# Will this change to a Trainium2 kernel pass its check?

The kernel runs 3 model parts in a row (swinl, vae, smol135) on the 8 cores of one Trainium2 chip. It is written with Tile and Bass and kept as a source tree under src/, which a build step joins into one file. The check builds it, runs it in the instruction-level simulator with the race detector on, and compares the outputs with a reference. The source before the change passes.

## The change

~~~diff
--- a/src/swinl/attn.py
+++ b/src/swinl/attn.py
@@ -41,6 +41,8 @@
     jobs = [(2 * t + j, k, 256 * k + 128 * t) for k in range(3) for t in range(2)]
     jobs += [(4, k, 768 + 128 * (k % 2)) for k in ((0, 1), (2,))[j]]
     for tile, k, col in jobs:
+        if j and p == 5 and col >= 512:
+            ps, col = m.bank[7][:].bitcast(BF16), col - 512
         i = P.transpose(out=ps[:, col : col + 128], in_=s.p[:, UNITS * (p % 3) + tile, 128 * k : 128 * k + 128], identity=m.c.eye)
     i.then_inc(l.pe, 1)
 def evacuate(m, l, p, at, j, dve=False):
@@ -49,12 +51,8 @@
     if p >= 4:
         q.wait_ge(l.pe, at.pe + PE[f"O{(p - 4) // 2}"])
     q.wait_ge(l.pe, at.pe + PE[f"{'TU'[j]}{p}"])
-    cols = slice(0, (1024, 896)[j])
-    if j and p == 5:
-        if not act:
-            q.wait_ge(l.act, at.act + ACT["F5"])
-        cols = slice(0, 448) if act else slice(448, 896)
-    out, ps = s.pt[:, p % 4, j, cols], m.bank[4 + j][:].bitcast(BF16)[:, cols]
+    n, first = ((1024, 896)[j], 0) if j == 0 or p < 5 else ((512, 0) if act else (384, 512))
+    out, ps = s.pt[:, p % 4, j, first : first + n], m.bank[7 if dve else 4 + j][:].bitcast(BF16)[:, 0:n]
     if act:
         q.activation(out=out, in_=ps, func=COPY).then_inc(l.act, 1)
     else:
~~~

## Review

The diff moves columns 512 and up of the second transpose group of pair 5 from bank 5 to bank 7 and drops a wait on F5. This look asks how attn.py orders the transposes, the evacuations and the other bank uses.

~~~text
$ cat -n src/swinl/attn.py | sed -n '1,80p'
1	from src.common.api import ALU, BF16, COPY, EXP, LN, X, ds
2	from src.common.stream import landed
3	from src.swinl import plan
4	from src.swinl.config import ACT, DVE, ON_ACT, PE, UNITS
5	def unit(m, u):
6	    return m.bank[u % 4][:, 0:320]
7	def scores(m, l, u, at):
8	    s, P, p, j = m.s, m.nc.tensor, u // UNITS, u % UNITS
9	    g, t = p // 2, j // 2
10	    if j == 0:
11	        P.wait_ge(l.pool, at.pool + p + 1)
12	        P.wait_ge(l.act, at.act + ACT[f"k{g}"])
13	        if p % 2 == 0:
14	            landed(P, m.rings[0], *plan.BIAS[g])
15	    if u >= 4:
16	        P.wait_ge(l.act, at.act + ACT[f"X{u - 4}"])
17	    ps = unit(m, u)
18	    parts = ((ps, 2 * p + j % 2),) if t < 2 else ((ps[0:64], 2 * p), (ps[64:128], 2 * p + 1))
19	    for out, h in parts:
20	        n = 128 if t < 2 else 64
21	        P.matmul(out, lhsT=m.c.flip[:, 0:n], rhs=s.bias[g][:, h % 4, 256 - 128 * t : 576 - 128 * t], start=True, stop=False)
22	        i = P.matmul(out, lhsT=s.qz[:, g, h % 4, 128 * t : 128 * t + n], rhs=s.kt[:, g, :], start=False, stop=True)
23	    i.then_inc(l.pe, 1)
24	def maximum(m, l, u, at):
25	    s, V = m.s, m.nc.vector
26	    V.wait_ge(l.pe, at.pe + PE[f"S{u}"])
27	    V.tensor_reduce(out=s.mx[:, u : u + 1], in_=unit(m, u), axis=X, op=ALU.max, negate=True).then_inc(l.dve, 1)
28	def exp(m, l, u, at):
29	    s, S, p = m.s, m.nc.scalar, u // UNITS
30	    if p >= 3 and u % UNITS == 0:
31	        S.wait_ge(l.pe, at.pe + max(PE[f"T{p - 3}"], PE[f"U{p - 3}"]))
32	    S.wait_ge(l.dve, at.dve + DVE[f"M{u}"])
33	    S.activation(out=s.p[:, u % 15, 0:320], in_=unit(m, u), func=EXP, bias=s.mx[:, u : u + 1]).then_inc(l.act, 1)
34	def flip(m, l, p, at, j):
35	    s, P = m.s, m.nc.tensor
36	    P.wait_ge(l.act, at.act + ACT[f"X{UNITS * p + 4}"])
37	    before = f"{'EF'[j]}{p - 1}"
38	    if p:
39	        P.wait_ge(*((l.act, at.act + ACT[before]) if before in ACT else (l.dve, at.dve + DVE[before])))
40	    ps = m.bank[4 + j][:].bitcast(BF16)
41	    jobs = [(2 * t + j, k, 256 * k + 128 * t) for k in range(3) for t in range(2)]
42	    jobs += [(4, k, 768 + 128 * (k % 2)) for k in ((0, 1), (2,))[j]]
43	    for tile, k, col in jobs:
44	        i = P.transpose(out=ps[:, col : col + 128], in_=s.p[:, UNITS * (p % 3) + tile, 128 * k : 128 * k + 128], identity=m.c.eye)
45	    i.then_inc(l.pe, 1)
46	def evacuate(m, l, p, at, j, dve=False):
47	    s, act = m.s, j == 1 and p in ON_ACT and not dve
48	    q = m.nc.scalar if act else m.nc.vector
49	    if p >= 4:
50	        q.wait_ge(l.pe, at.pe + PE[f"O{(p - 4) // 2}"])
51	    q.wait_ge(l.pe, at.pe + PE[f"{'TU'[j]}{p}"])
52	    cols = slice(0, (1024, 896)[j])
53	    if j and p == 5:
54	        if not act:
55	            q.wait_ge(l.act, at.act + ACT["F5"])
56	        cols = slice(0, 448) if act else slice(448, 896)
57	    out, ps = s.pt[:, p % 4, j, cols], m.bank[4 + j][:].bitcast(BF16)[:, cols]
58	    if act:
59	        q.activation(out=out, in_=ps, func=COPY).then_inc(l.act, 1)
60	    else:
61	        q.tensor_copy(out, ps).then_inc(l.dve, 1)
62	def mix(m, l, g, at):
63	    s, P = m.s, m.nc.tensor
64	    for name in (f"E{2 * g}", f"E{2 * g + 1}", f"F{2 * g}", f"{'G' if g == 2 else 'F'}{2 * g + 1}", *(("v0", "v1", "v2") if g == 0 else (f"N{g - 1}",))):
65	        P.wait_ge(*((l.act, at.act + ACT[name]) if name in ACT else (l.dve, at.dve + DVE[name])))
66	    for k in range(3):
67	        for i in range(4):
68	            pt, j, h = s.pt[:, (2 * g + i // 2) % 4], i % 2, 4 * g + i
69	            c = 768 + 128 * (k % 2) + 64 * j
70	            for bank, lhs in ((6, s.v[:, k, 32 * h : 32 * h + 32]), (7, m.c.ones[:, 0:32])):
71	                out = m.bank[bank][32 * i : 32 * i + 32, :]
72	                P.matmul(out[:, 0:256], lhsT=lhs, rhs=pt[:, j, 256 * k : 256 * k + 256], start=k == 0, stop=k == 2, skip_group_check=True)
73	                last = P.matmul(out[:, 256:320], lhsT=lhs, rhs=pt[:, k // 2, c : c + 64], start=False, stop=k == 2, skip_group_check=True)
74	    last.then_inc(l.pe, 1)
75	def log(m, l, g, at):
76	    m.nc.scalar.wait_ge(l.pe, at.pe + PE[f"O{g}"])
77	    m.nc.scalar.activation(out=m.s.ln[:], in_=m.bank[7][:, 0:320], func=LN).then_inc(l.act, 1)
78	def reciprocal(m, l, g, at):
79	    s, S = m.s, m.nc.scalar
80	    S.wait_ge(l.act, at.act + ACT[f"L{g}"])
~~~

In flip the columns reach 512 only at k=2 and tile 4, so they sit last; mix writes bank 7 and log reads it. Hazards: U5 overwriting bank 7 before log 1 reads it, mix 2 or a later user overwriting it before G5, F5 and G5 counts, pt order between F5 and G5, another dve evacuation. The diff leaves the names E, F, G, T and U to be looked up in PE, ACT and DVE, imported from src/swinl/config.py on line 4 of attn.py. This look asks in which order each engine's list places them, and whether G occurs once.

~~~text
$ cat -n src/swinl/config.py | sed -n '1,80p'
1	D, WINDOW, OWN, HEADS, HEAD = 768, 320, 160, 12, 32
2	FEATS = 6
3	TILES = ((0, 128), (1, 128), (2, 64))
4	HIDDEN = 24
5	SCALE, EPS = 0.176776695, 1e-5
6	PAIRS, UNITS = 6, 5
7	PE_ORDER = (
8	    "Q0 K0 Q1 K1 S0 S1 S2 S3 S4 S5 S6 S7 T0 U0 S8 S9 Q2 S10 S11 S12 V1 U1 S13 T1 S14 S15 S16 K2 S17 U2 V0 T2 S18 V2 S19 S20 O0 "
9	    "T3 S21 U3 S22 S23 S24 O1 S25 S26 S27 S28 S29 T4 U4 T5 U5 O2"
10	).split()
11	DVE_ORDER = (
12	    "q0 q1 M0 M1 M2 M3 M4 M5 M6 M7 E0 F0 M8 M9 q2 M10 M11 M12 v1 F1 E1 M13 M14 M15 M16 M17 F2 v0 E2 M18 v2 M19 M20 E3 N0 C0 "
13	    "M21 M22 M23 M24 M25 M26 N1 C1 M27 M28 M29 E4 E5 G5 N2 C2"
14	).split()
15	ACT_ORDER = (
16	    "k0 k1 X0 X1 X2 X3 X4 X5 X6 X7 X8 X9 X10 X11 X12 X13 X14 k2 X15 X16 X17 X18 X19 X20 L0 R0 F3 X21 X22 X23 L1 R1 X24 X25 X26 "
17	    "X27 X28 X29 F4 F5 L2 R2"
18	).split()
19	PE, DVE, ACT = ({name: n + 1 for n, name in enumerate(order)} for order in (PE_ORDER, DVE_ORDER, ACT_ORDER))
20	ON_ACT = (3, 4, 5)
21	PROJECT_BANK = {"Q0": 7, "K0": 6, "Q1": 7, "K1": 6, "Q2": 7, "V1": 6, "K2": 7, "V0": 6, "V2": 7}
22	BANK_BEFORE = {"Q1": "q0", "K1": "k0", "Q2": "q1", "V1": "k1", "K2": "q2", "V0": "v1", "V2": "k2"}
~~~

The evacuation now selects bank 7 whenever dve is true, whatever the pair. This look asks where src names evacuate, flip or a dve argument, and which lines use the banks.

~~~text
$ grep -rnE 'evacuate|flip\(|dve=|bank|psum|PSUM' src
src/swinl/ln2.py:6:    ps = lambda k, c: m.bank[2 * k + c][:80, 0:384]
src/swinl/ln2.py:22:    spot = lambda f: m.bank[4 + f // 3][:].bitcast(BF16)[:, 160 * (f % 3) : 160 * (f % 3) + 160]
src/swinl/mlp.py:11:        ps, cols = m.bank[2 * k + c][:80, 0:384], slice(384 * c, 384 * c + 384)
src/swinl/mlp.py:22:        out = m.bank[6 + f // 3][:, 160 * (f % 3) : 160 * (f % 3) + 160]
src/swinl/mlp.py:30:            out = m.bank[6 + f // 3][:, 160 * (f % 3) + 80 * k : 160 * (f % 3) + 80 * k + 80]
src/swinl/mlp.py:45:        ps = m.bank[UP[u % 4]][:, 0:160]
src/swinl/front.py:7:    two = {"T": (attn.flip, 0), "U": (attn.flip, 1), "E": (attn.evacuate, 0), "F": (attn.evacuate, 1), "G": (attn.evacuate, 1, True)}
src/swinl/front.py:17:            (qkv.project if kind in "KQV" else qkv.evacuate)(m, l, name, at)
src/swinl/front.py:34:        ln1.run(m, l, pe=0, act=0, dve=3)
src/swinl/front.py:36:        at = Lanes(pe=7, act=6, dve=20, pool=2)
src/swinl/front.py:39:        at = at._replace(dve=at.dve + 1)
src/swinl/front.py:49:        done[l.act, act] = whole([c.vec[0], c.eps, s.mv, s.rs, s.ht, s.kt, s.p, s.mx, s.pt, s.ln, s.rec, *m.bank])
src/swinl/front.py:50:        done[l.pe, pe] = whole([c.tab16, c.ones, s.h, s.ht, s.wq, s.wk, s.wv, *s.bias, s.qz, s.kt, s.v, s.p, s.pt, s.xo, s.bo, c.rows[0], *m.bank])
src/swinl/front.py:51:        done[l.dve, dve] = done.get((l.dve, dve), []) + whole([c.tab16, c.tab32, c.ones, c.ones32, c.eps, c.vec[0], s.bo, c.rows1, s.x, s.h, s.st, s.mv, s.rs, s.ht, s.qt, s.v, s.bv, s.mx, s.pt, s.rec, s.mixo, *m.bank])
src/swinl/attn.py:6:    return m.bank[u % 4][:, 0:320]
src/swinl/attn.py:34:def flip(m, l, p, at, j):
src/swinl/attn.py:40:    ps = m.bank[4 + j][:].bitcast(BF16)
src/swinl/attn.py:46:def evacuate(m, l, p, at, j, dve=False):
src/swinl/attn.py:57:    out, ps = s.pt[:, p % 4, j, cols], m.bank[4 + j][:].bitcast(BF16)[:, cols]
src/swinl/attn.py:70:            for bank, lhs in ((6, s.v[:, k, 32 * h : 32 * h + 32]), (7, m.c.ones[:, 0:32])):
src/swinl/attn.py:71:                out = m.bank[bank][32 * i : 32 * i + 32, :]
src/swinl/attn.py:77:    m.nc.scalar.activation(out=m.s.ln[:], in_=m.bank[7][:, 0:320], func=LN).then_inc(l.act, 1)
src/swinl/attn.py:88:    V.tensor_tensor(out=s.mix[g][:], in0=v(m.bank[6][:, 0:320]), in1=v(s.rec[:, g % 2, :]), op=ALU.mult).then_inc(l.dve, 1)
src/swinl/back.py:11:        consts.evacuate(m, l, 1, 7)
src/swinl/back.py:16:        ln2.run(m, l, pe=1, act=0, dve=1)
src/swinl/back.py:17:        mlp.run(m, l, pe=7, act=7, dve=14)
src/swinl/back.py:18:        out.residual_out(m, l, pe=31, act=31, dve=22)
src/swinl/back.py:20:        out.stats(m, l, act=32, dve=25)
src/swinl/back.py:23:        done[l.act, 34] = whole([m.c.vec[1], m.c.eps, s.mv2, s.h2, s.rs2, s.nb2, s.h2t, s.hid, s.xr, *m.bank])
src/swinl/back.py:24:        done[l.dve, 26] = whole([m.c.vec[1], s.st2, s.mv2, s.rs2, s.nb2, s.h2, s.h2t, s.x1, s.xl, s.st1, *m.bank])
src/swinl/back.py:25:        done[l.pe, 33] = whole([m.c.rows[1], m.c.tab16, s.mixo, *s.mixr, s.wo, s.h2, s.h2t, *s.wup, *s.wdn, s.hid, s.x1, *m.bank])
src/swinl/back.py:28:    with m.tc.tile_critical(name="swinl_rows", done={(l.pe, 2): whole([s.xl, s.xr, m.c.tab16, *m.bank[:2]]), (l.dve, 1): whole([s.yo, m.bank[0]]), (l.act, 1): whole([s.yo, m.bank[1]])}):
src/swinl/qkv.py:14:    bank = m.bank[PROJECT_BANK[name]]
src/swinl/qkv.py:20:            i = P.matmul(bank[:p, 0:384], lhsT=s.ht[:, f, 128 * t : 128 * t + p], rhs=s.wv[:, f, :], start=f == 0, stop=f == FEATS - 1)
src/swinl/qkv.py:23:            i = P.matmul(bank[:, 0:320], lhsT=w[:, f, 128 * n : 128 * n + 128], rhs=s.ht[:, f, :], start=f == 0, stop=f == FEATS - 1)
src/swinl/qkv.py:25:def evacuate(m, l, name, at):
src/swinl/qkv.py:27:    bank = m.bank[PROJECT_BANK[name.upper()]]
src/swinl/qkv.py:33:        q.activation(out=s.kt[:, n, :], in_=bank[:, 0:320], func=IDENT, bias=column(m, "swinl_b_k", n)).then_inc(l.act, 1)
src/swinl/qkv.py:35:        q.tensor_scalar(out=s.qt[:, n, :], in0=bank[:, 0:320], scalar1=column(m, "swinl_b_q", n), scalar2=SCALE, op0=ALU.add, op1=ALU.mult).then_inc(l.dve, 1)
src/swinl/qkv.py:38:        q.tensor_tensor(out=s.v[:p, n, :], in0=bank[:p, 0:384], in1=s.bv[:p, :], op=ALU.add).then_inc(l.dve, 1)
(165 lines in all)
~~~

config.py lists F4 then F5 in ACT_ORDER, G5 once, and X29 after L1; G is the only entry in front.py with a third argument. But mix for g=2 names F4 and G5, not F5, so its reads of pt are a further hazard. This look asks whether front.py orders F5 before O2.

~~~text
$ cat -n src/swinl/front.py | sed -n '1,60p'
1	from src.common import consts, stream
2	from src.common.order import Lanes, whole
3	from src.swinl import attn, ln1, oproj, plan, qkv
4	from src.swinl.config import ACT, ACT_ORDER, DVE, DVE_ORDER, PAIRS, PE, PE_ORDER
5	def steps(m, l, at, second):
6	    one = {"S": attn.scores, "M": attn.maximum, "X": attn.exp, "O": attn.mix, "L": attn.log, "R": attn.reciprocal, "N": attn.divide, "C": attn.own_half}
7	    two = {"T": (attn.flip, 0), "U": (attn.flip, 1), "E": (attn.evacuate, 0), "F": (attn.evacuate, 1), "G": (attn.evacuate, 1, True)}
8	    for name in (*PE_ORDER, *DVE_ORDER, *ACT_ORDER):
9	        kind, n = name[0], int(name[1:])
10	        if name == "O2":
11	            oproj.start(m, l, at.act + ACT["X29"], second)
12	        if kind in one:
13	            one[kind](m, l, n, at)
14	        elif kind in two:
15	            two[kind][0](m, l, n, at, *two[kind][1:])
16	        else:
17	            (qkv.project if kind in "KQV" else qkv.evacuate)(m, l, name, at)
18	    for p in range(PAIRS):
19	        qkv.spread(m, l, p, at)
20	def run(m):
21	    nc, c, s, l = m.nc, m.c, m.s, m.lanes[0]
22	    done = {}
23	    with m.tc.tile_critical(name="swinl_front", done=done):
24	        first = plan.front(m)
25	        stream.send(m, m.rings[0], first)
26	        m.pid_dve = nc.vector.snap(nc.vector.partition_id())
27	        m.half_dve = nc.vector.snap(m.pid_dve % 2)
28	        pid = nc.sync.snap(nc.sync.partition_id())
29	        second = plan.back(m, pid)
30	        late = consts.late(m)
31	        nc.sync.wait_ge(l.dve, 3)
32	        stream.send(m, m.rings[0], second, len(first), late, m.latesem)
33	        consts.load(m, l)
34	        ln1.run(m, l, pe=0, act=0, dve=3)
35	        nc.scalar.preload_act_table_set("natural_log_exp_and_others")
36	        at = Lanes(pe=7, act=6, dve=20, pool=2)
37	        stream.landed(nc.vector, m.rings[0], plan.TABLES)
38	        nc.vector.tensor_copy(c.tab16[:, 128:256], c.tab32[:, 128:256]).then_inc(l.dve, 1)
39	        at = at._replace(dve=at.dve + 1)
40	        steps(m, l, at, len(first))
41	        nc.scalar.preload_act_table_set("sqrt_and_others")
42	        pe, act, dve, pool = at.pe + len(PE), at.act + len(ACT), at.dve + len(DVE), at.pool + PAIRS
43	        done |= stream.finished(m.rings[0], first + second)
44	        for g in range(3):
45	            done[l.dve, at.dve + DVE[f"N{g}"]] = [s.mix[g][:]]
46	        done[m.vecsem, 16 * len(consts.EARLY)] = [c.rows[0][:]]
47	        done[m.latesem, 16 * len(late)] = [c.rows[1][:]]
48	        done[l.pool, pool] = whole([s.qz, s.qt, s.p])
49	        done[l.act, act] = whole([c.vec[0], c.eps, s.mv, s.rs, s.ht, s.kt, s.p, s.mx, s.pt, s.ln, s.rec, *m.bank])
50	        done[l.pe, pe] = whole([c.tab16, c.ones, s.h, s.ht, s.wq, s.wk, s.wv, *s.bias, s.qz, s.kt, s.v, s.p, s.pt, s.xo, s.bo, c.rows[0], *m.bank])
51	        done[l.dve, dve] = done.get((l.dve, dve), []) + whole([c.tab16, c.tab32, c.ones, c.ones32, c.eps, c.vec[0], s.bo, c.rows1, s.x, s.h, s.st, s.mv, s.rs, s.ht, s.qt, s.v, s.bv, s.mx, s.pt, s.rec, s.mixo, *m.bank])
~~~

The listed orders put O2 last on PE, and F5 after F4 and before L2 and R2 on ACT, with mix naming only G5 for the second half of pair 5. This look asks which lines of the whole of src name F5, G5, O2 or a prefix list that could add a wait.

~~~text
$ grep -rnE 'F5|G5|O2|"F|'"'"'F'"'"'|ACT\[|DVE\[' src
src/swinl/config.py:9:    "T3 S21 U3 S22 S23 S24 O1 S25 S26 S27 S28 S29 T4 U4 T5 U5 O2"
src/swinl/config.py:13:    "M21 M22 M23 M24 M25 M26 N1 C1 M27 M28 M29 E4 E5 G5 N2 C2"
src/swinl/config.py:17:    "X27 X28 X29 F4 F5 L2 R2"
src/swinl/front.py:7:    two = {"T": (attn.flip, 0), "U": (attn.flip, 1), "E": (attn.evacuate, 0), "F": (attn.evacuate, 1), "G": (attn.evacuate, 1, True)}
src/swinl/front.py:10:        if name == "O2":
src/swinl/front.py:11:            oproj.start(m, l, at.act + ACT["X29"], second)
src/swinl/front.py:45:            done[l.dve, at.dve + DVE[f"N{g}"]] = [s.mix[g][:]]
src/swinl/attn.py:12:        P.wait_ge(l.act, at.act + ACT[f"k{g}"])
src/swinl/attn.py:16:        P.wait_ge(l.act, at.act + ACT[f"X{u - 4}"])
src/swinl/attn.py:32:    S.wait_ge(l.dve, at.dve + DVE[f"M{u}"])
src/swinl/attn.py:36:    P.wait_ge(l.act, at.act + ACT[f"X{UNITS * p + 4}"])
src/swinl/attn.py:39:        P.wait_ge(*((l.act, at.act + ACT[before]) if before in ACT else (l.dve, at.dve + DVE[before])))
src/swinl/attn.py:55:            q.wait_ge(l.act, at.act + ACT["F5"])
src/swinl/attn.py:64:    for name in (f"E{2 * g}", f"E{2 * g + 1}", f"F{2 * g}", f"{'G' if g == 2 else 'F'}{2 * g + 1}", *(("v0", "v1", "v2") if g == 0 else (f"N{g - 1}",))):
src/swinl/attn.py:65:        P.wait_ge(*((l.act, at.act + ACT[name]) if name in ACT else (l.dve, at.dve + DVE[name])))
src/swinl/attn.py:80:    S.wait_ge(l.act, at.act + ACT[f"L{g}"])
src/swinl/attn.py:82:        S.wait_ge(l.dve, at.dve + DVE["N0"])
src/swinl/attn.py:86:    V.wait_ge(l.act, at.act + ACT[f"R{g}"])
src/swinl/attn.py:91:    V.wait_ge(l.dve, at.dve + DVE[f"N{g}"])
src/swinl/qkv.py:11:        P.wait_ge(*((l.act, at.act + ACT[before]) if before in ACT else (l.dve, at.dve + DVE[before])))
src/swinl/qkv.py:44:        G.wait_ge(l.dve, at.dve + DVE[f"q{g}"])
~~~

front.py shows oproj.start called just before O2 with the count of X29; nothing in that file waits for F5, and the old F5 wait was attn.py line 55. This look asks whether oproj.start makes the PE wait for a larger ACT count.

~~~text
$ cat -n src/swinl/oproj.py | sed -n '1,50p'
1	from src.common.stream import landed
2	from src.swinl import plan
3	def spots(m):
4	    return [(k, c, m.bank[2 * k + c][:80, 0:384], slice(384 * c, 384 * c + 384)) for k in range(2) for c in range(2)]
5	def start(m, l, act, second):
6	    s, P = m.s, m.nc.tensor
7	    P.wait_ge(l.act, act)
8	    landed(P, m.rings[0], *(second + k for k in plan.RESIDUAL))
9	    for k, c, ps, cols in spots(m):
10	        P.matmul(ps, lhsT=m.c.eye[:80, :80], rhs=s.xo[:80, k, cols], start=True, stop=False)
11	        P.matmul(ps, lhsT=m.c.ones[:, 0:80], rhs=s.bo[:, cols], start=False, stop=False)
12	def run(m, l, pe):
13	    s, P = m.s, m.nc.tensor
14	    for g in range(3):
15	        for k, c, ps, cols in spots(m):
16	            P.matmul(ps, lhsT=s.mixo[:, g, 80 * k : 80 * k + 80], rhs=s.wo[:, g, cols], start=False, stop=False)
17	    for k, c, ps, cols in spots(m):
18	        for g in range(3):
19	            i = P.matmul(ps, lhsT=s.mixr[g][:, 80 * k : 80 * k + 80], rhs=s.wo[:, 3 + g, cols], start=False, stop=g == 2)
20	        i.then_inc(l.pe, 1)
~~~

This look asks which library files hold the race detector.

~~~text
$ grep -rnE 'race_detect|RaceDetect|[Dd]ata race|race condition|vector_clock' lib/concourse
(library or docs, not printed)
~~~

qkv.py also uses bank 7, for Q0, Q1, Q2, K2 and V2 in PROJECT_BANK. This look asks whether those projections end before U5 on PE and who reads their results.

~~~text
$ cat -n src/swinl/qkv.py | sed -n '1,55p'
1	from src.common.api import ALU, IDENT
2	from src.common.consts import column
3	from src.common.stream import landed
4	from src.swinl import plan
5	from src.swinl.config import ACT, BANK_BEFORE, DVE, FEATS, PE, PROJECT_BANK, SCALE, TILES
6	def project(m, l, name, at):
7	    s, P, n = m.s, m.nc.tensor, int(name[1])
8	    ring = m.rings[0]
9	    if name in BANK_BEFORE:
10	        before = BANK_BEFORE[name]
11	        P.wait_ge(*((l.act, at.act + ACT[before]) if before in ACT else (l.dve, at.dve + DVE[before])))
12	    if name in ("Q0", "K0", "V1"):
13	        landed(P, ring, *{"Q": plan.WQ, "K": plan.WK, "V": plan.WV}[name[0]])
14	    bank = m.bank[PROJECT_BANK[name]]
15	    for f in range(FEATS):
16	        if name == "Q0":
17	            P.wait_ge(l.act if f % 2 else l.dve, (at.act if f % 2 else at.dve) - 2 + f // 2)
18	        if name[0] == "V":
19	            t, p = TILES[n]
20	            i = P.matmul(bank[:p, 0:384], lhsT=s.ht[:, f, 128 * t : 128 * t + p], rhs=s.wv[:, f, :], start=f == 0, stop=f == FEATS - 1)
21	        else:
22	            w = s.wq if name[0] == "Q" else s.wk
23	            i = P.matmul(bank[:, 0:320], lhsT=w[:, f, 128 * n : 128 * n + 128], rhs=s.ht[:, f, :], start=f == 0, stop=f == FEATS - 1)
24	    i.then_inc(l.pe, 1)
25	def evacuate(m, l, name, at):
26	    s, V, S, n = m.s, m.nc.vector, m.nc.scalar, int(name[1])
27	    bank = m.bank[PROJECT_BANK[name.upper()]]
28	    q = S if name[0] == "k" else V
29	    if name == "v1":
30	        landed(q, m.rings[0], plan.BV)
31	    q.wait_ge(l.pe, at.pe + PE[name.upper()])
32	    if name[0] == "k":
33	        q.activation(out=s.kt[:, n, :], in_=bank[:, 0:320], func=IDENT, bias=column(m, "swinl_b_k", n)).then_inc(l.act, 1)
34	    elif name[0] == "q":
35	        q.tensor_scalar(out=s.qt[:, n, :], in0=bank[:, 0:320], scalar1=column(m, "swinl_b_q", n), scalar2=SCALE, op0=ALU.add, op1=ALU.mult).then_inc(l.dve, 1)
36	    else:
37	        p = TILES[n][1]
38	        q.tensor_tensor(out=s.v[:p, n, :], in0=bank[:p, 0:384], in1=s.bv[:p, :], op=ALU.add).then_inc(l.dve, 1)
39	def spread(m, l, p, at):
40	    s, G, g = m.s, m.nc.gpsimd, p // 2
41	    if p == 0:
42	        G.wait_ge(l.pool, at.pool)
43	    if p % 2 == 0:
44	        G.wait_ge(l.dve, at.dve + DVE[f"q{g}"])
45	    for h in (2 * (p % 2), 2 * (p % 2) + 1):
46	        i = G.tensor_copy(s.qz[32 * h : 32 * h + 32, g, h, :], s.qt[32 * h : 32 * h + 32, g, :])
47	    i.then_inc(l.pool, 1)
~~~

On ACT, oproj.start waits for the count passed, X29's, and no later one; its other wait is landed, for the residual transfers. And qkv.project adds no F5 wait; its bank 7 jobs precede U5 in PE_ORDER. The library search pointed to race_detector.pyi, line 112 for the class. This look asks what that file shows of the class.

~~~text
$ cat -n lib/concourse/race_detector.pyi | sed -n '1,80p'
(library or docs, not printed)
~~~

The same library file holds the class from line 112 on. This look asks what its methods record at a semaphore wait.

~~~text
$ cat -n lib/concourse/race_detector.pyi | sed -n '108,186p'
(library or docs, not printed)
~~~

The stub's methods did not show how a wait joins clocks. attn.py lines 57 and 68 index the same slot of pt. The reads show no wait on F5 before O2. Does the check report those pt accesses?

## Verdict

1. The change puts columns 512 to 895 of U5 into bank 7, columns 0 to 383. G5 copies them from there; F5 copies columns 0 to 511 from bank 5. G5 no longer waits for F5.
2. Overwriting bank 7 in U5: flip waits for X29 (attn.py 36), which follows L1 in ACT_ORDER (config.py 15-18), so log 1 has read it. The projections into bank 7 precede U5 on PE, and V2's result was awaited as v2 in mix 0. Closed.
3. O2 overwriting bank 7: mix 2 waits for G5 (attn.py 64-65). Closed. G is the only entry passing the third argument (front.py 7), and G5 occurs once. Closed.
4. Counts: no increment is added or moved, and the new wait set has no cycle. F5 and G5 write disjoint columns and read different banks. Closed.
5. O2 reading pt: for g=2, mix waits for E4, E5, F4, G5 and N1, not F5. Before, G5's wait on F5 (attn.py 55) carried that order. On ACT, oproj.start waits for X29 and nothing later, and F4 precedes F5 there. F5 writes pt slot 5 % 4 = 1, j=1, columns 0 to 511; mix with i=3 reads slot (4 + 1) % 4 = 1, j=1, columns 0 to 255 at k=0. Nothing orders this write and read. This weighs most and fires as a data race. How the detector joins clocks was not readable in the stub, so its report is likely rather than seen.

Forecast: data race.

## The check

~~~text
tile_stack_swinl_vae_smol135.py: 32 modules, 1459 lines
E   concourse.bass_interp.WorkerRaceCondition: Worker process crashed during simulation: 1 (exit code 1), 2 (exit code 1), 3 (exit code 1), 4 (exit code 1), 5 (exit code 1), 6 (exit code 1), 7 (exit code 1), 8 (exit code 1)
E   Worker 1 raised bass_rust.RaceCondition: Single-core race (core 0)
E   READ(timed_kernel/s_pt_124) without proper synchronization with prior op WRITE(timed_kernel/s_pt_124) which is Activation instruction #50, but this READ is only synchronized with Activation instructions through #49.
E   Prior Instruction I-1095 : ACT Activation wait:S[a_pe]>=60 out=[dt.bfloat16@timed_kernel/s_pt_124_set+3072:[[8192, 128], [1, 512]]] in=[dt.bfloat16@bank5_set:[[1024, 128], [1, 512]], 0, 1, 0] func=ActivationFunctionType.Copy  update:S[a_act]++1 layer=timed_kernel
E   Current Instruction I-867 :  PE Matmult out=[dt.float32@bank6_set+49152:[[512, 32], [1, 256]]] in=[dt.bfloat16@timed_kernel/s_pt_124_set+3072:[[8192, 128], [1, 256]], dt.bfloat16@timed_kernel/s_v_121_set+352:[[1152, 128], [1, 32]]] start_tensor_calc=True stop_tensor_calc=False tile_size=(128, 32) tile_position=(0, 96)  layer=timed_kernel
E   Prior WRITE AP: PhysicalAccessPattern(ap=[[8192, 128], [1, 512]], offset=3072, dtype=dt.bfloat16, dynamic_ap_info=None, memref='timed_kernel/s_pt_124', memsetref='timed_kernel/s_pt_124_set', shape_register=None, bass_ap=None)
E   Current READ AP: PhysicalAccessPattern(ap=[[8192, 128], [1, 256]], offset=3072, dtype=dt.bfloat16, dynamic_ap_info=None, memref='timed_kernel/s_pt_124', memsetref='timed_kernel/s_pt_124_set', shape_register=None, bass_ap=None)
E   Shadow view of prior WRITE:583
E   Shadow view of current READ:447
E   Prior Instruction Traceback:
E     File "test_sim_stack_swinl_vae_smol135.py", line 1161, in test_tile_stack_swinl_vae_smol135
E       _rtest()
E     File "test_sim_stack_swinl_vae_smol135.py", line 867, in test_tile_stack_swinl_vae_smol135
E       _ret = tile_stack_swinl_vae_smol135_kernel(tc, ins, outs)
E     File "src/main.py:22, in tile_stack_swinl_vae_smol135_kernel
E       schedule__run(tc, ins, outs)
E     File "src/schedule.py:27, in schedule__run
E       schedule__layers(m)
E     File "src/schedule.py:30, in schedule__layers
E       swinl_front__run(m)
E     File "src/swinl/front.py:40, in swinl_front__run
E       swinl_front__steps(m, l, at, len(first))
E     File "src/swinl/front.py:15, in swinl_front__steps
E       two[kind][0](m, l, n, at, *two[kind][1:])
E     File "src/swinl/attn.py:57, in swinl_attn__evacuate
E       q.activation(out=out, in_=ps, func=common_api__COPY).then_inc(l.act, 1)
E   Current Instruction Traceback:
E     File "test_sim_stack_swinl_vae_smol135.py", line 1161, in test_tile_stack_swinl_vae_smol135
E       _rtest()
E     File "test_sim_stack_swinl_vae_smol135.py", line 867, in test_tile_stack_swinl_vae_smol135
E       _ret = tile_stack_swinl_vae_smol135_kernel(tc, ins, outs)
E     File "src/main.py:22, in tile_stack_swinl_vae_smol135_kernel
E       schedule__run(tc, ins, outs)
E     File "src/schedule.py:27, in schedule__run
E       schedule__layers(m)
E     File "src/schedule.py:30, in schedule__layers
E       swinl_front__run(m)
E     File "src/swinl/front.py:40, in swinl_front__run
E       swinl_front__steps(m, l, at, len(first))
E     File "src/swinl/front.py:13, in swinl_front__steps
...
E     File "src/swinl/attn.py:70, in swinl_attn__mix
E       P.matmul(out[:, 0:256], lhsT=lhs, rhs=pt[:, j, 256 * k : 256 * k + 256], start=k == 0, stop=k == 2, skip_group_check=True)
E   caused by RuntimeError: in instruction I-867: OpDebugInfo(OpDebugInfoData { op_name: None, tensorizer_id: None, filename: Some("tile_stack_swinl_vae_smol135.py"), lineno: Some(915), bass_funcname: Some("swinl_attn__mix"), kernel_name: Some("test_tile_stack_swinl_vae_smol135:timed_kernel"), 
E   (The other workers' errors are in this exception's `raised`, and on stderr.)
1 failed
~~~

## Finding the cause

The check answered yes: it reports the read of pt by mix as unordered with the write by F5. The traceback names evacuate and mix. Does a direct wait for F5 in mix clear the report and leave no other?

The message is a RaceCondition on s_pt_124: the PE matmul of mix, tile position (0, 96), reads 256 columns at offset 3072 that the ACT copy of evacuate for F5 writes (512 columns at offset 3072, from bank 5). Offset 3072 is pt slot 1, j=1, the slot of pair 5. The PE is ordered with ACT only through #49, the write is #50: for g=2, mix waits for F4 and G5, and F5 is the next ACT step after F4. Before the change, G5 on the vector engine waited for F5, so the wait for G5 covered both copies. The change deleted that wait with the lines "if not act" and q.wait_ge(l.act, at.act + ACT["F5"]), and gave mix no wait of its own for F5.

~~~diff
--- a/src/swinl/attn.py
+++ b/src/swinl/attn.py
@@ -59,7 +59,7 @@
         q.tensor_copy(out, ps).then_inc(l.dve, 1)
 def mix(m, l, g, at):
     s, P = m.s, m.nc.tensor
-    for name in (f"E{2 * g}", f"E{2 * g + 1}", f"F{2 * g}", f"{'G' if g == 2 else 'F'}{2 * g + 1}", *(("v0", "v1", "v2") if g == 0 else (f"N{g - 1}",))):
+    for name in (f"E{2 * g}", f"E{2 * g + 1}", f"F{2 * g}", f"F{2 * g + 1}", *(("G5",) if g == 2 else ()), *(("v0", "v1", "v2") if g == 0 else (f"N{g - 1}",))):
         P.wait_ge(*((l.act, at.act + ACT[name]) if name in ACT else (l.dve, at.dve + DVE[name])))
     for k in range(3):
         for i in range(4):
~~~

The check likely passes. The PE waits for both F5 on ACT and G5 on the vector engine before O2, which orders the reads of both column ranges of pt. F5 and G5 stay free to run side by side on banks 5 and 7, and no cycle arises, since neither waits for O2.

~~~text
tile_stack_swinl_vae_smol135.py: 32 modules, 1459 lines
Relative error of output 0 in the simulator: 3.998e-03
Relative error of output 1 in the simulator: 4.599e-03
Relative error of output 2 in the simulator: 5.428e-03
1 passed
~~~

## Why

In src/swinl/attn.py, F5 on the Activation engine and G5 on the vector engine each fill part of the second half of pair 5 in tile s_pt, and mix for g=2 reads both parts on the PE. Before the change, G5 waited for F5, and mix waited for G5. The change removed G5's wait and left mix without one for F5; the check raised RaceCondition: the matmul's read was synchronized with Activation only through #49, while the write was #50. With the move to bank 7 kept and F5 added to the waits of mix, the check passed, which ties the failure to that missing order.

Mix's read of what F5 wrote raced when neither mix nor G5 waited for F5, and held when G5 waited for F5 and mix for G5, or when mix waited for both.

Read before the verdict: src/swinl/attn.py:1-80, src/swinl/config.py:1-80, src/swinl/front.py:1-60, src/swinl/oproj.py:1-50, src/swinl/qkv.py:1-55, lib/concourse/race_detector.pyi:1-80, lib/concourse/race_detector.pyi:108-186.
